# Will this change to a Trainium2 kernel pass its check?

The kernel runs 3 model parts in a row (loftr, citri, dsdec) on the 8 cores of one Trainium2 chip. It is written with Tile and Bass and kept as a source tree under src/, which a build step joins into one file. The check builds it, runs it in the instruction-level simulator with the race detector on, and compares the outputs with a reference. The source before the change passes.

## The change

~~~diff
--- a/src/common/exchange.py
+++ b/src/common/exchange.py
@@ -7,6 +7,12 @@
             cc.wait_inc(recv, inc, acquire=[dst])
         return cc.last_trigger
 GATHER = dict(repeat="R p f -> S p R f")
+def probe(k, i, sem, value):
+    pool = k.nc.gpsimd
+    for arm in pool.switch_core_id(n=CHIP_ARMS):
+        pool.wait_ge(sem, value)
+        pool.remote_sem_update(remote_sem=getattr(k.pair, f"dbg{i}"), local_sem=getattr(k.sent, f"dbg{i}"), **target(arm, arm.logical % 8 ^ 1))
+    pool.wait_ge(getattr(k.pair, f"dbg{i}"), 16)
 def to_partner(k, ready, dst, src, there, credit=None, more=None):
     pool = k.nc.gpsimd
     for arm in pool.switch_core_id(n=CHIP_ARMS):
--- a/src/common/kernel.py
+++ b/src/common/kernel.py
@@ -19,7 +19,7 @@
         self.ring = [tc.alloc_semaphore(f"ring{i}") for i in range(RING)]
         self.go = tc.alloc_semaphore("go")
         self.small, self.fin, self.mark = sems("small", SMALL), sems("fin", SECTIONS), sems("mark", MARKS)
-        self.far, self.sent, self.own = sems("far", ROWS, fresh=True), sems("sent", ROWS + " pair"), sems("own", "y0 y1")
-        self.pair = sems("pair", "credit h3 parts", fresh=True)
+        self.far, self.sent, self.own = sems("far", ROWS, fresh=True), sems("sent", ROWS + " pair dbg0 dbg1 dbg2 dbg3 dbg4"), sems("own", "y0 y1")
+        self.pair = sems("pair", "credit h3 parts dbg0 dbg1 dbg2 dbg3 dbg4", fresh=True)
         self.y1 = tc.nc.dram_tensor("y1_every", [1024, 1024], BF)
 
--- a/src/schedule.py
+++ b/src/schedule.py
@@ -3,7 +3,7 @@
 from src.citri import norm as norm2
 from src.citri import out as out2
 from src.citri import plan as plan2
-from src.common import consts, rows, stream
+from src.common import consts, exchange, rows, stream
 from src.common.kernel import START
 from src.common.sections import close, section, solo
 from src.dsdec import cache, context, final, latent, scores, vectors, weights
@@ -68,17 +68,22 @@
         wo, up, rest = load.weights(k, "w_o", "w_mup", "w_mdown")
         stream.run(k, plan1.WO, [wo, load3.cache(k, 0), *stream.pieces(up), load3.cache(k, 1), *stream.pieces(rest)])
         n = load2.taps(k, n)
-        n = conv.diagonals(k, n, range(8))
-        n = down.begin(k, n)
+        pool = n
         n = state.total(k, n)
+        exchange.probe(k, 0, k.pe, n.pe)
         n = query.mix(k, n)
         n = o = oproj.run(k, n)
+        exchange.probe(k, 1, k.pe, n.pe)
+        n2 = conv.diagonals(k, pool, range(8))
+        n2 = down.begin(k, n2)
+        n = n._replace(pool=n2.pool)
         late = []
         def more(n):
             late.extend((n.pe, ((0, 7, n.act - 1, 0),)))
             return cache.turned(k, n, 1, late[1])
         n = mlp.norm(k, n, *between(k, 0, (3, 4, 0, 0)), more)
         n = mlp.up(k, n)
+        exchange.probe(k, 2, k.pe, n.pe)
         n = cache.copied(k, n, 1, late[1], late[0], alone=True)
         vectors.vectors(k)
         n = vectors.turn(k, n)
@@ -87,11 +92,13 @@
         stream.run(k, plan2.WDOWN, load2.second(k, o.pe))
         stream.run(k, plan3.WUK, [load3.keys(k), *load3.queries(k)])
         down.bias(k)
+        exchange.probe(k, 3, k.pe, n.pe)
         n, ready = conv.edges(k, n)
         n = load2.columns(k, vectors.columns(k, n, 2), 3)
         n = conv.run(k, n, ready)
         c = n.pe
         n = norm2.bias(k, vectors.blank(k, n))
+        exchange.probe(k, 4, k.pe, c)
         k.nc.gpsimd.nop().then_inc(k.mark.begun, 1)
         pe, one, two = [], ((4, 6, n.act + 5, 0),), []
         def fill(i, n):
~~~

## Review

The diff adds exchange.probe, five dbg semaphores in k.pair and k.sent, and moves conv.diagonals and down.begin behind oproj.run. How do the source lines around the moved calls in src/schedule.py read, and which counts is each call given?

~~~text
$ cat -n src/schedule.py | sed -n '1,80p'
1	from src.citri import conv, down, gate, pair, up
2	from src.citri import load as load2
3	from src.citri import norm as norm2
4	from src.citri import out as out2
5	from src.citri import plan as plan2
6	from src.common import consts, rows, stream
7	from src.common.kernel import START
8	from src.common.sections import close, section, solo
9	from src.dsdec import cache, context, final, latent, scores, vectors, weights
10	from src.dsdec import down as down3
11	from src.dsdec import load as load3
12	from src.dsdec import mlp as mlp3
13	from src.dsdec import oproj as oproj3
14	from src.dsdec import plan as plan3
15	from src.dsdec import query as query3
16	from src.loftr import kv, load, mlp, norm, oproj, out, query, state
17	from src.loftr import plan as plan1
18	def first(k):
19	    with section(k, "state", "01234567", plan1.STATE, ("state", 4, "ssend")):
20	        load.start(k)
21	        n = consts.fixed(k, START)
22	        n = kv.counts(k, state.blank(k, n))
23	        k.nc.tensor.wait_ge(k.dve, 1)
24	        consts.warm(k, 3, 38)
25	        n = g = norm.gains(k, n)
26	        consts.warm(k, 3, 8)
27	        n = s = norm.stats(k, n, 0)
28	        n = r = norm.rows(k, n, 0, s.act)
29	        consts.warm(k, 3, 24)
30	        n, ready = norm.blocks(k, n, 0, r.pe, g.act)
31	        n = s = norm.stats(k, n, 1)
32	        n = p = kv.first(k, n, 0, ready)
33	        n = u = norm.rows(k, n, 1, s.act)
34	        n = m = kv.low(k, n, 0, p.pe)
35	        n, ready = norm.blocks(k, n, 1, u.pe, g.act)
36	        n = e = kv.power(k, n, 0, m.dve)
37	        k.nc.tensor.wait_ge(k.pool, 3)
38	        n = p = kv.second(k, n, 0, ready)
39	        n = m = kv.low(k, n, 1, p.pe)
40	        n = kv.keys(k, n, 0, e.act)
41	        n = p = kv.first(k, n, 1)
42	        n = e = kv.power(k, n, 1, m.dve)
43	        n = kv.values(k, n, 0, p.pe)
44	        n = p = kv.second(k, n, 1)
45	        f = n
46	        n = kv.keys(k, n, 1, e.act)
47	        n = kv.values(k, n, 1, p.pe)
48	        consts.warm(k, 5, 4)
49	        kv.state(k, f, 0, k.mark.state)
50	        n = kv.state(k, n, 1, k.mark.state)
51	        n = query.project(k, n)
52	        n = load.columns(k, n)
53	        n = oproj.begin(k, n)
54	        n = consts.means(k, n)
55	        close(k, n, "state")
56	    return n
57	def between(k, b, bank):
58	    before = []
59	    def wait(n):
60	        before.append(n.pe)
61	        return cache.turned(k, n, b, (bank,))
62	    return wait, lambda n: cache.copied(k, n, b, (bank,), before[0], alone=True)
63	def second(k, n):
64	    a = k.a
65	    with section(k, "dense", "4567", plan1.DENSE + plan2.DENSE, ("begun", 1, "h3 y0r"), ("norm3", 1, "wup", "0123")):
66	        k.nc.sync.wait_ge(k.dve, n.dve)
67	        n = mlp.bias(k, n)
68	        wo, up, rest = load.weights(k, "w_o", "w_mup", "w_mdown")
69	        stream.run(k, plan1.WO, [wo, load3.cache(k, 0), *stream.pieces(up), load3.cache(k, 1), *stream.pieces(rest)])
70	        n = load2.taps(k, n)
71	        n = conv.diagonals(k, n, range(8))
72	        n = down.begin(k, n)
73	        n = state.total(k, n)
74	        n = query.mix(k, n)
75	        n = o = oproj.run(k, n)
76	        late = []
77	        def more(n):
78	            late.extend((n.pe, ((0, 7, n.act - 1, 0),)))
79	            return cache.turned(k, n, 1, late[1])
80	        n = mlp.norm(k, n, *between(k, 0, (3, 4, 0, 0)), more)
~~~

In src/schedule.py, conv.diagonals (line 71) and down.begin (line 72) ran before state.total with the chained counts n. The lines seen so far did not show the body of conv.diagonals. Which engine writes the diagonals in src/citri/conv.py, which waits does it carry, and where do edges and run wait for them?

~~~text
$ cat -n src/citri/conv.py | sed -n '1,80p'
1	from src.citri.config import CONV_N, FIRST, ORDER, OWN_IN, OWN_OUT, TAPS
2	from src.common.ops import OP, spread
3	from src.common.gemm import product
4	BANKS = (0, 1, 7)
5	def diagonals(k, n, blocks):
6	    k.nc.gpsimd.wait_ge(k.act, n.act)
7	    for b in blocks:
8	        taps = k.a.vc2[:, 0:88].rearrange("p (j b) -> p j b", b=8)[:, :, b]
9	        k.nc.gpsimd.affine_select(out=k.a.diag[:, b], in_=spread(taps, 2, 128), compare_op=OP.is_equal, fill=0.0, base=0,
10	                                  pattern=[[0, TAPS], [-1, 128]], channel_multiplier=1).then_inc(k.pool, 1)
11	    return n._replace(pool=n.pool + len(blocks))
12	def edges(k, n):
13	    nc, a = k.nc, k.a
14	    early, late = (128, 6, 2), (122, 6, 3)
15	    for engine, sem, h, (first, m, e) in ((nc.gpsimd, k.pool, 0, early), (nc.gpsimd, k.pool, 0, late), (nc.vector, k.dve, 1, early), (nc.gpsimd, k.pool, 1, late)):
16	        cols = a.y0c[:, 2 * h:2 * h + 2, first:first + m]
17	        engine.wait_ge(*((k.act, n.act) if h else (k.dve, n.dve)))
18	        engine.tensor_scalar(cols, cols, a.edge[:, e:e + 1], None, OP.mult).then_inc(sem, 1)
19	    at = 0
20	    for first, m in OWN_IN:
21	        nc.gpsimd.tensor_copy(a.y0o[:, :, at:at + m], a.y0c[:, :, first:first + m]).then_inc(k.pool, 1)
22	        at += m
23	    ready = (((k.pool, n.pool + 2),), ((k.pool, n.pool + 3), (k.dve, n.dve + 1)))
24	    return n._replace(dve=n.dve + 1, pool=n.pool + 5), ready
25	def run(k, n, ready):
26	    nc, a = k.nc, k.a
27	    for s, b in enumerate(ORDER):
28	        for sem, value in ready[s // 4] if s % 4 == 0 else ():
29	            nc.tensor.wait_ge(sem, value)
30	        out = a.f32(BANKS[s // 3])[:, (s % 3) * CONV_N:(s % 3 + 1) * CONV_N]
31	        ins = product(k, out, ((a.diag[:, b, j, :], a.y0c[:, b % 4, FIRST + j:FIRST + j + CONV_N]) for j in range(TAPS)))
32	        if s in (2, 5, 7):
33	            ins.then_inc(k.pe, 1)
34	            n = n._replace(pe=n.pe + 1)
35	    return n
36	def parts(a, i):
37	    out, at, m = [], 0, (3, 3, 2)[i]
38	    bank = a.f32(BANKS[i])[:, 0:m * CONV_N].rearrange("p (b c) -> p b c", b=m)
39	    for first, n in OWN_OUT:
40	        out.append((bank[:, :, first:first + n], slice(3 * i, 3 * i + m), slice(at, at + n), m))
41	        at += n
42	    return out
~~~

The lines seen so far did not show the body of down.begin. Which engine and semaphore does down.begin in src/citri/down.py use?

~~~text
$ cat -n src/citri/down.py | sed -n '1,70p'
1	from src.citri.config import NEXT, SUM, VEC
2	from src.citri.pair import HALF
3	from src.citri.plan import WDOWN
4	from src.common import stream
5	from src.common.gemm import block, product
6	from src.common.ops import AF, OP
7	W, BANK = 14, 5
8	def begin(k, n):
9	    a = k.a
10	    k.nc.gpsimd.memset(a.pat[:, 0:6], 1.0).then_inc(k.pool, 1)
11	    k.nc.gpsimd.memset(a.pat[:, 6:7], 128.0).then_inc(k.pool, 1)
12	    k.nc.gpsimd.memset(a.pat[:, 7:14], 0.0).then_inc(k.pool, 1)
13	    return n._replace(pool=n.pool + 3)
14	def bias(k):
15	    k.nc.sync.dma_start(out=k.a.brow[0:1, 0:2, :].rearrange("o i c -> o (i c)"), in_=k.ins["citri_b_down0"].rearrange("(o c) -> o c", o=1)).then_inc(k.small.bdown, 16)
16	def rows(k, n, act):
17	    nc, a = k.nc, k.a
18	    out = [a.f32(BANK)[:, o * W:o * W + W] for o in range(8)]
19	    def piece(i):
20	        nc.tensor.wait_ge(k.act, act + i + 1)
21	        for o in range(8):
22	            ins = nc.tensor.matmul(out[o], block(a.wdown, i, o), a.hid2[:, i, :, NEXT.start:SUM + 1:2], start=False, stop=i == 7, skip_group_check=True)
23	        return ins
24	    def between(o):
25	        if o == 0:
26	            stream.wait(nc.tensor, k, WDOWN)
27	            nc.tensor.wait_ge(k.small.bdown, 16)
28	            nc.tensor.wait_ge(k.act, act)
29	            for i in range(8):
30	                nc.tensor.matmul(out[i], a.brow[:, i // 4, i % 4 * 128:i % 4 * 128 + 128], a.pat[:], start=i == 0, stop=False, skip_group_check=True)
31	        elif o > 1:
32	            piece(o - 2)
33	        if o == 7:
34	            piece(6)
35	            piece(7).then_inc(k.pe, 1)
36	    return between
37	def partial(k, n, blocks, act):
38	    nc, a = k.nc, k.a
39	    for i, o in enumerate(blocks):
40	        out = a.f32(o % 4)[:, 0:128]
41	        if o >= 4:
42	            nc.tensor.wait_ge(k.act, act + o - 3)
43	        product(k, out, ((block(a.wdown, i, o), a.hid2[:, i, 1, 0:128]) for i in range(8))).then_inc(k.pe, 1)
44	        at = VEC["b_down"] + o
45	        bias = a.vc2[:, at:at + 1]
46	        (nc.scalar if o < 5 else nc.vector).wait_ge(k.pe, n.pe + i + 1)
47	        if o < 5:
48	            nc.scalar.activation(out=a.psend[:, o, :], in_=out, func=AF.Identity, bias=bias).then_inc(k.act, 1)
49	        else:
50	            nc.vector.tensor_scalar(a.psend[:, o, :], out, bias, None, OP.add).then_inc(k.dve, 1)
51	    late = sum(o >= 5 for o in blocks)
52	    return n._replace(pe=n.pe + len(blocks), act=n.act + len(blocks) - late, dve=n.dve + late)
53	def own(k, n, blocks):
54	    for o in blocks:
55	        ins = product(k, k.a.f32(6 + o // 4)[:, o % 4 * 128:o % 4 * 128 + 128], ((block(k.a.wdown, i, o), k.a.hid2[:, i, 0, 0:128]) for i in range(8)))
56	        if o % 4 == 3:
57	            ins.then_inc(k.pe, 1)
58	            n = n._replace(pe=n.pe + 1)
59	    return n
60	def scaled(k, n, pe):
61	    for o in range(8):
62	        k.nc.scalar.wait_ge(k.pe, pe - 1 + o // 4)
63	        k.nc.scalar.mul(k.a.yT[:, o, :], k.a.f32(6 + o // 4)[:, o % 4 * 128:o % 4 * 128 + 128], k.a.gl[:, 2, o:o + 1]).then_inc(k.act, 1)
64	    return n._replace(act=n.act + 8)
65	def received(k, n):
66	    a = k.a
67	    k.nc.vector.wait_ge(k.pair.parts, HALF)
68	    for o in range(8):
69	        k.nc.vector.scalar_tensor_tensor(a.y1T[:, o, :], a.precv[:, o, :], a.gl[:, 2, o:o + 1], a.y0o[:, o % 4, :], OP.mult, OP.add).then_inc(k.dve, 1)
70	    return n._replace(dve=n.dve + 8)
~~~

The lines seen so far did not show how sems allocates semaphores. How does src/common/kernel.py allocate far, sent, own and pair?

~~~text
$ cat -n src/common/kernel.py | sed -n '1,70p'
1	from collections import namedtuple
2	from types import SimpleNamespace
3	from src.common.arena import Arena
4	from src.common.ops import BF
5	Counts = namedtuple("Counts", "pe act dve pool")
6	START = Counts(0, 0, 0, 0)
7	RING = 8
8	SMALL = "gains taps citri dsdec edge x0 x1 loftr keys values latent bdown"
9	SECTIONS = "state dense pair gate attend project mlp final"
10	MARKS = "begun keep0 keep1 norm3 state gate kvs qs mixs os hid3 pair y0 y0r y1r h3 parts rows1 y1 out0 out1 out2 out3"
11	ROWS = "y0 y1 fs"
12	class Kernel:
13	    def __init__(self, tc, ins, outs):
14	        def sems(kind, names, **options):
15	            return SimpleNamespace(**{n: tc.alloc_semaphore(f"{kind}_{n}", **options) for n in names.split()})
16	        self.tc, self.nc, self.ins, self.outs = tc, tc.nc, ins, outs
17	        self.a = Arena(tc.nc)
18	        self.pe, self.act, self.dve, self.pool = (tc.alloc_semaphore(f"at_{n}") for n in Counts._fields)
19	        self.ring = [tc.alloc_semaphore(f"ring{i}") for i in range(RING)]
20	        self.go = tc.alloc_semaphore("go")
21	        self.small, self.fin, self.mark = sems("small", SMALL), sems("fin", SECTIONS), sems("mark", MARKS)
22	        self.far, self.sent, self.own = sems("far", ROWS, fresh=True), sems("sent", ROWS + " pair"), sems("own", "y0 y1")
23	        self.pair = sems("pair", "credit h3 parts", fresh=True)
24	        self.y1 = tc.nc.dram_tensor("y1_every", [1024, 1024], BF)
~~~

Hazards opened: pool counts of 11 (8 in conv.py line 11, 3 in down.py line 13) mis-chained; dbg counts; semaphore supply. Which lines in src increment or wait on k.pool or read n.pool?

~~~text
$ grep -rnE 'k\.pool|\.pool\b|pool=' src
src/citri/down.py:10:    k.nc.gpsimd.memset(a.pat[:, 0:6], 1.0).then_inc(k.pool, 1)
src/citri/down.py:11:    k.nc.gpsimd.memset(a.pat[:, 6:7], 128.0).then_inc(k.pool, 1)
src/citri/down.py:12:    k.nc.gpsimd.memset(a.pat[:, 7:14], 0.0).then_inc(k.pool, 1)
src/citri/down.py:13:    return n._replace(pool=n.pool + 3)
src/citri/gate.py:11:    nc.gpsimd.wait_ge(k.pool, n.pool)
src/citri/conv.py:10:                                  pattern=[[0, TAPS], [-1, 128]], channel_multiplier=1).then_inc(k.pool, 1)
src/citri/conv.py:11:    return n._replace(pool=n.pool + len(blocks))
src/citri/conv.py:15:    for engine, sem, h, (first, m, e) in ((nc.gpsimd, k.pool, 0, early), (nc.gpsimd, k.pool, 0, late), (nc.vector, k.dve, 1, early), (nc.gpsimd, k.pool, 1, late)):
src/citri/conv.py:21:        nc.gpsimd.tensor_copy(a.y0o[:, :, at:at + m], a.y0c[:, :, first:first + m]).then_inc(k.pool, 1)
src/citri/conv.py:23:    ready = (((k.pool, n.pool + 2),), ((k.pool, n.pool + 3), (k.dve, n.dve + 1)))
src/citri/conv.py:24:    return n._replace(dve=n.dve + 1, pool=n.pool + 5), ready
src/schedule.py:37:        k.nc.tensor.wait_ge(k.pool, 3)
src/common/sections.py:8:    for engine, sem, count in ((k.nc.tensor, k.pe, n.pe), (k.nc.scalar, k.act, n.act), (k.nc.vector, k.dve, n.dve), (k.nc.gpsimd, k.pool, n.pool)):
src/common/consts.py:14:    nc.gpsimd.memset(a.ident[:], 0.0).then_inc(k.pool, 1)
src/common/consts.py:15:    nc.gpsimd.wait_ge(k.pool, n.pool + 1)
src/common/consts.py:16:    nc.gpsimd.affine_select(out=a.ident[:], in_=a.ident[:], compare_op=OP.not_equal, fill=1.0, base=0, pattern=[[-1, 128]], channel_multiplier=1).then_inc(k.pool, 1)
src/common/consts.py:17:    nc.gpsimd.memset(a.hT[:, :, NP:], 0.0).then_inc(k.pool, 1)
src/common/consts.py:18:    return n._replace(dve=n.dve + 8, pool=n.pool + 3)
src/common/kernel.py:18:        self.pe, self.act, self.dve, self.pool = (tc.alloc_semaphore(f"at_{n}") for n in Counts._fields)
src/loftr/norm.py:8:    k.nc.tensor.wait_ge(k.pool, 2)
src/loftr/kv.py:26:        k.nc.gpsimd.tensor_copy(k.a.vv[:, t, 0:groups, 64:65], k.a.edge[:, t:t + 1].unsqueeze(1).broadcast_to([128, groups, 1])).then_inc(k.pool, 1)
src/loftr/kv.py:27:    return n._replace(pool=n.pool + 2)
src/loftr/kv.py:56:    for sem, value in ((k.dve, n.dve), (k.act, n.act), (k.pool, n.pool)):
src/loftr/state.py:5:    k.nc.gpsimd.memset(k.a.sn[:], 0.0).then_inc(k.pool, 1)
src/loftr/state.py:6:    k.nc.gpsimd.memset(k.a.sd[:], 0.0).then_inc(k.pool, 1)
src/loftr/state.py:7:    return n._replace(pool=n.pool + 2)
src/dsdec/final.py:5:    k.nc.gpsimd.memset(k.a.fall[:], 0.0).then_inc(k.pool, 1)
src/dsdec/final.py:6:    return n._replace(pool=n.pool + 1)
src/dsdec/vectors.py:14:    nc.gpsimd.memset(a.turn[:], 0.0).then_inc(k.pool, 1)
src/dsdec/vectors.py:16:        nc.gpsimd.wait_ge(k.pool, n.pool + i + 1)
src/dsdec/vectors.py:18:                                channel_multiplier=-1).then_inc(k.pool, 1)
src/dsdec/vectors.py:22:    nc.vector.wait_ge(k.pool, n.pool + 3)
src/dsdec/vectors.py:26:    return n._replace(dve=n.dve + 3, pool=n.pool + 3)
src/dsdec/vectors.py:30:        k.nc.gpsimd.memset(t, 0.0).then_inc(k.pool, 1)
src/dsdec/vectors.py:36:    return n._replace(dve=n.dve + 7, pool=n.pool + 2)
src/dsdec/vectors.py:38:    k.nc.gpsimd.memset(w[:, :, 352:384], 0.0).then_inc(k.pool, 1)
src/dsdec/vectors.py:39:    return n._replace(pool=n.pool + 1)
~~~

The grep showed pool increments in down.py, conv.py, consts.py, kv.py, state.py lines 5 to 6, final.py and vectors.py; none in query, oproj or state.total's lines is visible. Since the five pair.dbg semaphores are fresh and the diff holds no wait for k.sent.dbg0 to dbg4, which library lines define fresh semaphores?

~~~text
$ grep -rnE 'fresh: bool|fresh=True|fresh semaphore|``fresh``|def alloc_semaphore' lib/concourse
(library or docs, not printed)
~~~

The grep pointed to tile_rust.pyi lines 734 to 749 on the fresh supply. What do these lines set for ten more semaphores, five of them fresh?

~~~text
$ cat -n lib/concourse/tile_rust.pyi | sed -n '725,775p'
(library or docs, not printed)
~~~

tile_rust.pyi says that the semaphores of alloc_semaphore are reset and given back at the close of the context, unless a critical section has already returned them through free_semaphores, but the probes' k.sent.dbg0 to dbg4 have no wait before that in the diff. Does rows.py wait k.sent.y0, y1 and fs after each send?

~~~text
$ cat -n src/common/rows.py | sed -n '1,50p'
1	from concourse import mybir
2	from src.common.cores import CHIP_ARMS, arrivals, engines, target
3	def arm_sends(k, arm, places, far, sent, ready=()):
4	    pool, rank = k.nc.gpsimd, arm.logical % 8
5	    if rank:
6	        for sem, value in ready:
7	            pool.wait_ge(sem, value)
8	        for dst, src in places[rank]:
9	            pool.remote_dma(dst, src, remote_sem=far, local_sem=sent, **target(arm, 0))
10	        pool.nop().then_inc(far, arrivals(len(places[rank])))
11	def send(k, *what, ends=()):
12	    for arm in k.nc.gpsimd.switch_core_id(n=CHIP_ARMS):
13	        for one in what:
14	            arm_sends(k, arm, *one)
15	        for sem, count in ends if arm.logical % 8 else ():
16	            k.nc.gpsimd.wait_ge(sem, engines(arm) * count)
17	def keep(k, places, own, ready):
18	    k.nc.sync.wait_ge(*ready)
19	    for dst, src in places[0]:
20	        k.nc.sync.dma_start(out=dst, in_=src).then_inc(own, 16)
21	def landed(k, every, far, count, own, mark):
22	    sp = k.nc.sync
23	    sp.clobber_nop([sp.lower_ap(t) for t in every])
24	    for sem, value in ((far, arrivals(count)), own):
25	        sp.wait_ge(sem, value)
26	    sp.nop().then_inc(mark, 1)
27	def store(k, stores, send=None, **options):
28	    first = k.nc.sync.partition_id() == 0
29	    for out, rows in stores:
30	        store = k.nc.sync.dma_start(out=out, in_=rows, cond=first, **options)
31	        if send:
32	            order = mybir.DependencyInfo(mybir.DependencyClass.Sync, mybir.DependencyReason.DATA)
33	            k.tc.add_manual_dep(store.ins, send.ins.name, order, reason="behind the send")
34	    k.tc.no_sync_barrier()
~~~

rows.py lines 15 to 16 wait the local side only via ends. The lines printed before did not settle who waits the local side of the existing sends. Which src lines pass ends to rows.send or read sent and dbg semaphores, so that a comparison with the unwaited k.sent.dbg0 to dbg4 is possible?

~~~text
$ grep -rnE 'sent\b|ends=' src
src/schedule.py:204:    pair.norm(k, lambda arm: rows.arm_sends(k, arm, out.places(k), k.far.y0, k.sent.y0, ((k.mark.y0r, 1),)), *out.every(k), a.y0r[:])
src/schedule.py:221:        rows.send(k, (out2.places(k, k.y1), k.far.y1, k.sent.y1, ((k.mark.y1r, 1),)))
src/schedule.py:246:    sent = mlp3.gather_hidden(k)
src/schedule.py:247:    rows.store(k, [(k.outs[1][:, :], k.y1[:, :])], sent, max_dma_last_dim=512)
src/schedule.py:251:        k.nc.gpsimd.wait_ge(k.sent.pair, 48)
src/common/rows.py:3:def arm_sends(k, arm, places, far, sent, ready=()):
src/common/rows.py:9:            pool.remote_dma(dst, src, remote_sem=far, local_sem=sent, **target(arm, 0))
src/common/rows.py:11:def send(k, *what, ends=()):
src/common/exchange.py:17:        pool.remote_dma(dst, src, remote_sem=there, local_sem=k.sent.pair, **other)
src/common/exchange.py:19:            pool.remote_sem_update(remote_sem=credit, local_sem=k.sent.pair, **other)
src/common/kernel.py:22:        self.far, self.sent, self.own = sems("far", ROWS, fresh=True), sems("sent", ROWS + " pair"), sems("own", "y0 y1")
src/dsdec/final.py:9:    rows.send(k, (places, k.far.fs, k.sent.fs, ((k.dve, n.dve),)), ends=((k.sent.y0, 3), (k.sent.y1, 2), (k.sent.fs, 1)))
~~~

final.py line 9 waits sent.y0, y1 and fs, schedule.py line 251 waits sent.pair; no wait for sent.dbg0 to dbg4 appears in src or in the diff. Which library lines describe a reported race between a semaphore's clear and an unwaited increment?

~~~text
$ grep -rnE '[Ss]emaphore race|(unwaited|unordered|in.flight|not ordered|outstanding).*(clear|semaphore|increment)|clear.*(race|in flight|unordered|outstanding)' lib/concourse
(library or docs, not printed)
~~~

The grep pointed to rdh_allgather.py line 444, where a drain of outbound sends protects a later sem_clear, but did not show the detector's own rule. What do the lines around it say a kernel must wait for before its semaphores are cleared?

~~~text
$ cat -n lib/concourse/kernels/custom_comms/rdh_allgather.py | sed -n '430,465p'
(library or docs, not printed)
~~~

The gather in rdh_allgather.py waits on its send semaphore so that the clear by cleanup_on_exit comes behind its last send; the detector's exact rule was not shown. What does the check report on the changed kernel, in which the local side of the five probes stays unwaited?

## Verdict

1. The change moves conv.diagonals and down.begin behind oproj.run and adds five partner probes on gpsimd with new pair.dbg and sent.dbg semaphores.
2. Pool counts: the grep for k.pool shows no increment in state.total, query or oproj, so n2.pool still adds 8 and 3. conv.run waits n.pool + 2 (conv.py lines 23 and 29), which follows the moved writes in pool order; this closes it.
3. Local side: every existing local semaphore is waited before the end, sent.y0, y1 and fs in final.py line 9, sent.pair in schedule.py line 251. No line waits for sent.dbg0 to dbg4. tile_rust.pyi lines 734 to 747 say such semaphores are cleared when the context closes, unless free_semaphores has already returned them in a critical section, and rdh_allgather.py lines 444 to 445 wait against a race of this kind, between the clear by cleanup_on_exit and the last send.
4. This weighs most: the local increments are not ordered with the clear, so the detector likely reports a semaphore race. Its exact rule and the supply of ten more ids stay open.

Forecast: semaphore race.

## The check

~~~text
tile_stack_loftr_citri_dsdec.py: 49 modules, 1755 lines
E   concourse.bass_interp.WorkerRaceCondition: Worker process crashed during simulation: 1 (exit code 1), 2 (exit code 1), 3 (exit code 1), 4 (exit code 1), 5 (exit code 1), 6 (exit code 1), 7 (exit code 1), 8 (exit code 1)
E   Worker 1 raised bass_rust.SemaphoreRace: Pool (I-8677) clears semaphore 164:sent_dbg0 from 16 to 0 but is not ordered after these increments of it, which may then land after it:
E     Pool (I-632) (incremented it to 16)
E   (The other workers' errors are in this exception's `raised`, and on stderr.)
1 failed
~~~

## Finding the cause

The message names Pool (I-8677) clearing sent_dbg0 from 16 to 0, unordered after Pool (I-632) which raised it to 16. Which lines of the changed src now wait on or raise dbg semaphores, and where does the k.sent.pair wait stand?

~~~text
$ grep -rnE 'dbg|probe|wait_ge\(k\.sent' src
src/schedule.py:73:        exchange.probe(k, 0, k.pe, n.pe)
src/schedule.py:76:        exchange.probe(k, 1, k.pe, n.pe)
src/schedule.py:86:        exchange.probe(k, 2, k.pe, n.pe)
src/schedule.py:95:        exchange.probe(k, 3, k.pe, n.pe)
src/schedule.py:101:        exchange.probe(k, 4, k.pe, c)
src/schedule.py:258:        k.nc.gpsimd.wait_ge(k.sent.pair, 48)
src/common/exchange.py:10:def probe(k, i, sem, value):
src/common/exchange.py:14:        pool.remote_sem_update(remote_sem=getattr(k.pair, f"dbg{i}"), local_sem=getattr(k.sent, f"dbg{i}"), **target(arm, arm.logical % 8 ^ 1))
src/common/exchange.py:15:    pool.wait_ge(getattr(k.pair, f"dbg{i}"), 16)
src/common/kernel.py:22:        self.far, self.sent, self.own = sems("far", ROWS, fresh=True), sems("sent", ROWS + " pair dbg0 dbg1 dbg2 dbg3 dbg4"), sems("own", "y0 y1")
src/common/kernel.py:23:        self.pair = sems("pair", "credit h3 parts dbg0 dbg1 dbg2 dbg3 dbg4", fresh=True)
~~~

The grep over the changed src shows which dbg semaphores have waits. Do the other workers in check.log name the same semaphore, sent_dbg0, or others as well?

~~~text
$ grep -rnE 'SemaphoreRace|clears semaphore|increment' check.log
30:bass_rust.SemaphoreRace: Pool (I-8677) clears semaphore 164:sent_dbg0 from 16 to 0 but is not ordered after these increments of it, which may then land after it:
45:bass_rust.SemaphoreRace: Pool (I-8677) clears semaphore 164:sent_dbg0 from 16 to 0 but is not ordered after these increments of it, which may then land after it:
60:bass_rust.SemaphoreRace: Pool (I-8677) clears semaphore 164:sent_dbg0 from 16 to 0 but is not ordered after these increments of it, which may then land after it:
75:bass_rust.SemaphoreRace: Pool (I-8677) clears semaphore 164:sent_dbg0 from 16 to 0 but is not ordered after these increments of it, which may then land after it:
90:bass_rust.SemaphoreRace: Pool (I-8677) clears semaphore 164:sent_dbg0 from 16 to 0 but is not ordered after these increments of it, which may then land after it:
105:bass_rust.SemaphoreRace: Pool (I-8677) clears semaphore 164:sent_dbg0 from 16 to 0 but is not ordered after these increments of it, which may then land after it:
120:bass_rust.SemaphoreRace: Pool (I-8677) clears semaphore 164:sent_dbg0 from 16 to 0 but is not ordered after these increments of it, which may then land after it:
135:bass_rust.SemaphoreRace: Pool (I-8677) clears semaphore 164:sent_dbg0 from 16 to 0 but is not ordered after these increments of it, which may then land after it:
151:E   Worker 1 raised bass_rust.SemaphoreRace: Pool (I-8677) clears semaphore 164:sent_dbg0 from 16 to 0 but is not ordered after these increments of it, which may then land after it:
152:E     Pool (I-632) (incremented it to 16)
~~~

check.log prints the same clear of sent_dbg0 from 16 to 0 nine times, the last in the summary for Worker 1, and the changed src holds waits for pair.dbg alone on exchange.py line 15. Do waits for all five sent.dbg semaphores beside the sent.pair wait end the race?

The message names Pool (I-8677), which clears sent_dbg0 from 16 to 0 and is not ordered after the Pool increment that raised it to 16. Line 14 of src/common/exchange.py, added by the change, gives k.sent.dbg0 to dbg4 as local_sem of remote_sem_update. Line 15 waits for k.pair.dbg alone, which shows that the partner's signal has arrived, not that the core's own update has finished counting. The grep over src shows no wait for a k.sent.dbg semaphore; line 258 of src/schedule.py waits for k.sent.pair only. The local increment is thus free to land after the clear at the close of the context. Waits for 16 on each of the five, on gpsimd in the final section, order the clear behind them.

~~~diff
--- a/src/schedule.py
+++ b/src/schedule.py
@@ -256,6 +256,8 @@
         n = d = down3.down(k, n)
         final.send(k, d)
         k.nc.gpsimd.wait_ge(k.sent.pair, 48)
+        for i in range(5):
+            k.nc.gpsimd.wait_ge(getattr(k.sent, f"dbg{i}"), 16)
         consts.warm(k, 1, 30)
         n = final.total(k, n)
         close(k, n, "final")
~~~

The check likely passes: each sent.dbg semaphore is raised to 16 by one update and is then waited for on Pool ahead of its clear. The five probes and the moved diagonals stay where the change put them. A second fault that the race hid remains possible.

~~~text
tile_stack_loftr_citri_dsdec.py: 49 modules, 1757 lines
Relative error of output 0 in the simulator: 2.717e-03
Relative error of output 1 in the simulator: 4.004e-03
Relative error of output 2 in the simulator: 4.572e-03
1 passed
~~~

## Why

In src/common/exchange.py the change's probe passes k.sent.dbg0 to dbg4 as local_sem of remote_sem_update, but waits afterwards for k.pair.dbg alone. The failing run reports SemaphoreRace: Pool clears sent_dbg0 from 16 to 0 without being ordered after the Pool increment that raised it to 16. The patch added Pool waits for 16 on all five sent.dbg semaphores behind the k.sent.pair wait in src/schedule.py, left the moved conv.diagonals and down.begin in place, and that version passed. The message names sent_dbg0 only, and the waits were added together, so the runs do not isolate dbg1 to dbg4. In these runs the k.sent semaphores given as local_sem held where the sending core's Pool waited for their counts in the final section, and the check failed on sent_dbg0 while it had no such wait.

Read before the verdict: src/schedule.py:1-80, src/citri/conv.py:1-80, src/citri/down.py:1-70, src/common/kernel.py:1-70, lib/concourse/tile_rust.pyi:725-775, src/common/rows.py:1-50, lib/concourse/kernels/custom_comms/rdh_allgather.py:430-465.
